# Will this change to a Trainium2 kernel pass its check?

The kernel runs 3 model parts in a row (pythia410, gru, glmedge) on the 8 cores of one Trainium2 chip. It is written with Tile and Bass and kept as a source tree under src/, which a build step joins into one file. The check builds it, runs it in the instruction-level simulator with the race detector on, and compares the outputs with a reference. The source before the change passes.

## The change

~~~diff
--- a/src/common/exchange.py
+++ b/src/common/exchange.py
@@ -11,7 +11,8 @@
         g, (turn, i) = self.pool.eng, divmod(self.k, self.depth)
         self.k += 1
         self.pool.wait(*after)
-        ins = g.remote_dma_broadcast_einops(dst, src, remote_sem=self.arrive[i], local_sem=self.sent[i], **how)
+        g.remote_dma_broadcast_einops(dst, src, remote_sem=self.arrive[i], local_sem=self.sent[i], **how)
+        self.pool.flag()
         return (self.arrive[i], 16 * (turn + 1)), (self.sent[i], g.remote_dma_broadcast_local_sem_inc * (turn + 1))
     def settle(self, lane):
         inc = self.pool.eng.remote_dma_broadcast_local_sem_inc
--- a/src/common/lanes.py
+++ b/src/common/lanes.py
@@ -1,7 +1,7 @@
 class Lane:
     def __init__(self, tc, eng, name, lanes):
         self.eng, self.sem, self.n, self.base, self.seen, self.last = eng, tc.alloc_semaphore(f"lane_{name}"), 0, 0, {}, -1
-        self.marks, self.lanes = [], lanes
+        self.marks, self.lanes, self.name = [], lanes, name
         lanes[self.sem.num] = self
     def mark(self, ins):
         at = int(ins.ins.name.split("-")[1])
@@ -12,6 +12,10 @@
         self.n += 1
         self.marks.append(at)
         return self.sem, self.n
+    def flag(self):
+        if self.n > self.base:
+            self.wait((self.sem, self.n))
+        return self.mark(self.eng.nop())
     def wait(self, *marks):
         for sem, n in filter(None, marks):
             if self.seen.get(sem.num, 0) < n:
@@ -20,9 +24,8 @@
                     self.eng.wait_ge(sem, n - base)
                 self.seen[sem.num] = n
 class Lanes:
-    def __init__(self, tc, name=""):
+    def __init__(self, tc):
         nc, lanes = tc.nc, {}
         for k, eng in (("pe", nc.tensor), ("act", nc.scalar), ("dve", nc.vector), ("pool", nc.gpsimd), ("sp", nc.sync)):
-            setattr(self, k, Lane(tc, eng, name + k, lanes))
-        self.all = list(lanes.values())
+            setattr(self, k, Lane(tc, eng, k, lanes))
 
--- a/src/common/sections.py
+++ b/src/common/sections.py
@@ -9,21 +9,23 @@
         for i in list(b.instructions)[before.get(b.name, 0):]:
             for pair in re.findall(r"sym_ap\(([\w/]+)\)|@([\w/]+?)_set", str(i)):
                 for n in names.intersection(pair):
-                    key = n, ENGINES[i.engine]
-                    out[key] = max(out.get(key, 0), int(i.name.split("-")[1]))
+                    last = out.setdefault(n, {})
+                    last[ENGINES[i.engine]] = max(last.get(ENGINES[i.engine], 0), int(i.name.split("-")[1]))
     return out
 def close(lanes, nc, before, tensors):
-    for lane in lanes.all:
-        lane.wait((lane.sem, lane.n)) if lane.n > lane.base else None
-        lane.mark(lane.eng.nop())
-    last, done = uses(nc, before, tensors), {}
-    for name in ENGINES.values():
-        lane = getattr(lanes, name)
-        done[lane.sem, lane.n - lane.base] = []
-        for t in tensors:
-            if (t.name, name) in last:
-                at = bisect_left(lane.marks, last[t.name, name]) + 1
-                done.setdefault((lane.sem, at), []).append(t[(slice(None),) * len(t.shape)])
+    work = [lanes.pe, lanes.act, lanes.dve, lanes.pool]
+    for lane in work:
+        lane.flag()
+    last = uses(nc, before, tensors)
+    done = {(lane.sem, lane.n - lane.base): [] for lane in work}
+    for t in tensors:
+        used, ap = last.get(t.name, {}), t[(slice(None),) * len(t.shape)]
+        for lane in work:
+            if lane.name in used:
+                done.setdefault((lane.sem, bisect_left(lane.marks, used[lane.name]) + 1), []).append(ap)
+        if set(used) == {"sp"}:
+            done.setdefault((lanes.pool.sem, 1), []).append(ap)
+    for lane in work:
         lane.base, lane.marks = lane.n, []
     return done
 
--- a/src/glmedge/loads.py
+++ b/src/glmedge/loads.py
@@ -6,16 +6,16 @@
                for a, k in enumerate(("cos", "sin")) for r in range(2)]
 def keys(m, stream, i, q):
     src = i["k_past"].rearrange("b o (s j) e -> s (b o) j e", s=P)[:, 4 * q:4 * q + 4]
-    m.kc_in[q] = stream.load(m.kc[:, q % 2], src, m.kc_free[q % 2])
+    m.kc_in[q] = stream.pieces(m.kc[:, q % 2], src, 1, 2, m.kc_free[q % 2])
 def values(m, stream, i):
     src = i["v_past"].rearrange("b o (s j) e -> s (b o) j e", s=P)
     m.vc_in = stream.pieces(m.vc[:], src, 1, 12)
 def kv_weights(m, stream, i):
     m.wkv_in = [x for a, k in enumerate(("w_k", "w_v"))
-                for x in stream.pieces(m.wkv[:, :, a * P:(a + 1) * P], i[k].rearrange("(k p) c -> p k c", p=P), 1, 2)]
+                for x in stream.pieces(m.wkv[:, :, a * P:(a + 1) * P], i[k].rearrange("(k p) c -> p k c", p=P), 1, 4)]
 def q_weights(m, stream, i, half, *free):
     src, c = i["w_q"].rearrange("(k p) c -> p k c", p=P), slice(256 * half, 256 * half + 256)
     m.wq_in += stream.pieces(m.wq[:, :, c], src[:, :, c], 1, 8, *free)
 def out_weights(m, stream, i, *free):
-    m.wo_in = stream.pieces(m.wo[:], i["w_o"].rearrange("(k p) c -> p k c", p=P), 1, 4, *free)
+    m.wo_in = stream.pieces(m.wo[:], i["w_o"].rearrange("(k p) c -> p k c", p=P), 1, 8, *free)
 
--- a/src/glmedge/prepare.py
+++ b/src/glmedge/prepare.py
@@ -26,7 +26,7 @@
 def keys(L, m, k, ring, q):
     pe, lane = L.pe, L.act if q % 2 else L.dve
     bank = ring.take(pe)
-    pe.wait(m.kc_in[q], k.ready)
+    pe.wait(*m.kc_in[q], k.ready)
     out = bank.bf16(BF16, 8, P)
     for i in range(8):
         ins = turn(pe, out[:, i, :], m.kc[:, q % 2, i // 2, i % 2, :], k.ident)
--- a/src/gru/loads.py
+++ b/src/gru/loads.py
@@ -11,6 +11,6 @@
         src = i[k].rearrange("(k p) c -> p k c", p=P)
         setattr(m, w + "_in", [stream.load(getattr(m, w)[:, :, g, :], src[:, :, bass.ds(pid * P + g * 1024, P)]) for g in range(3)])
 def mlp(m, stream, i):
-    m.wo_in, m.wup_in, m.wdn_in = (stream.pieces(w[:], i[k].rearrange("(k p) c -> p k c", p=P), 1, n)
-                                   for w, k, n in ((m.wo, "w_o", 1), (m.wup, "w_mup", 2), (m.wdn, "w_mdown", 2)))
+    m.wup_in, m.wo_in, m.wdn_in = (stream.pieces(w[:], i[k].rearrange("(k p) c -> p k c", p=P), 1, n)
+                                   for w, k, n in ((m.wup, "w_mup", 4), (m.wo, "w_o", 2), (m.wdn, "w_mdown", 4)))
 
--- a/src/main.py
+++ b/src/main.py
@@ -69,8 +69,7 @@
                     getattr(w.X, n).settle(w.L.pool)
                 w.L.pool.wait(*w.hello)
             w.S.settle(w.L.sp)
-            if rows[0] is w.y0d[0]:
-                w.L.sp.wait((w.L.pe.sem, w.L.pe.n))
+            w.L.sp.wait((w.L.pe.sem, w.L.pe.n))
             done |= close(w.L, tc.nc, before, [*tensors, *rows_all])
         done, rows_in = {}, tc.alloc_semaphore(f"rows_in{len(w.rows_in)}")
         w.rows_in.append(rows_in)
--- a/src/pythia410/up.py
+++ b/src/pythia410/up.py
@@ -13,7 +13,5 @@
         act.wait(m.xT_done[c], m.hid_free[c % 2])
         m.hid_in[c] = act.mark(act.eng.activation(m.hid[:, c % 2, h, :], bank.f32(CH), ACT.Gelu_apprx_tanh, bias=m.bup[:, h:h + 1]))
         bank.free = (m.hid_in[c],)
-        if h == 3 and c < 4:
-            table(L, m, k)
         yield 1.0
 
--- a/src/schedule.py
+++ b/src/schedule.py
@@ -67,8 +67,9 @@
     for c in range(5):
         yield from up(w.L, w.p, w.k, w.ring, c)
 def tables(w):
-    table(w.L, w.p, w.k)
-    yield 0.0
+    while True:
+        table(w.L, w.p, w.k)
+        yield 0.0
 def fillers(w):
     while True:
         warm(w.L, w.ring, 2, w.k.ident[:], w.k.wide[:], w.k.rest)
@@ -114,23 +115,20 @@
     yield from output(L, e, k, ring, w.X, w.Q, w.pid, w.y2d)
 def later_loads(w):
     S, p, g, e = w.S, w.p, w.g, w.e
-    S.longest, S.ahead = 512, 8
     loads.down_weights(p, S, w.pi)
     yield 0.0
+    S.longest, S.ahead = 512, 8
+    S.lane.wait(p.land_in[1])
     loads.columns(p, S, w.pi, w.pid)
     g_loads.recurrent(g, S, w.gi, w.pid)
     yield 0.0
-    for q in range(2):
-        e_loads.keys(e, S, w.ei, q)
-    yield 0.0
+    S.ahead = 2
     g_loads.mlp(g, S, w.gi)
     yield 0.0
-    S.ahead = 3
-    for q in range(2, 6):
+    for q in range(6):
         e_loads.keys(e, S, w.ei, q)
         yield 0.0
         if q == 3:
-            S.lane.wait(*p.recv_in[1], g.h_in[1])
             e_loads.kv_weights(e, S, w.ei)
             e_loads.values(e, S, w.ei)
             yield 0.0
@@ -141,11 +139,11 @@
     e_loads.out_weights(e, S, w.ei, p.xT_done[4])
     yield 0.0
 ORDER = (
-    ("NPNPN FF N TP FF FF UU BB UU O LL BBBB T X",
-     "FF L O BBBB UU B FF UUX LT BFBBFBBBBBB",
-     "F O C BB F BBBB C T X G FF GG UU C BBBB M UU B KK LL BFBBFBBFGBFGGBBB 0",
-     "F C BB F BBBB C X O BBBB 0 G FF GG UU KK C BBBB L UU B 0 BFB0BFB0BFGBFGGBBB",
-     "L F C BB F BBBB C 0 BBBB 0 G FF GG UU C BBBB LLL UU B 1 BFBBFEBBFGB1FGGEBFBBF L"),
+    ("L NPNPN FF N TP FF FF UU BB UU A O L BBBB T X",
+     "FF O BBBB UU B FF UUX LLL A BFBBFBBBBBBT",
+     "F O C BB F BBBB C X UU FF C T UU BBBB G B GG A KK LLL BFBBFBBFGBFGGBBB",),
+    ("0 F C BB F BBBB C 0 M BBBB X O UU FF C UU KK BBBB G B GG A L 0 BFB0BFB0BFGBFGGBBB",),
+    ("LL F C BB F BBBB C 0 BBBB 0 UU FF C UU 1 BBBB G B GG A LL BFBBFEBBFGB1FGGEBFBBF",),
     ("C BB EEE BB 2 BB 1 BB C 1 G GG E 1 BB K E BB K E 2 BB E E BBBB C 1 2 E G GG B 2 E BB",),
     ("BB 2 E 3 BB E BBE B 3 3 E E 3 E 3 2 EEE",),
     ("CCC",),
@@ -154,7 +152,7 @@
 def parts(w):
     chains = dict(P=prepares(w), N=norms(w.L, w.p, w.k, w.ring), F=fronts(w), U=ups(w), X=spreads(w), B=backs(w), C=close(w), T=late_sends(w), O=others(w), G=gru_steps(w), W=fillers(w), A=tables(w),
                   M=g_prepare.mlp(w.L, w.g, w.v, w.ring), K=glm_keys(w), E=glm(w), L=later_loads(w))
-    rows = (w.y0d[0:3], 512), ([w.y0d[3], *w.y1d[0:2]], 512), ([w.y1d[2], w.y2d], 4096), ([w.y0d[4]], 4096), ([w.y1d[3]], 4096)
+    rows = ([w.y0d[0]], 512), ([w.y0d[1]], 512), ([w.y0d[2], w.y1d[0]], 512), ([w.y0d[3], w.y1d[1]], 512), ([w.y1d[2], w.y2d], 4096), ([w.y0d[4]], 4096), ([w.y1d[3]], 4096)
     chains |= {str(n): gru_rows(w, n) for n in range(len(GROUPS))}
     begin(w)
     for lines, done in zip(ORDER, rows, strict=True):
~~~

## Review

The diff rewrites close() in src/common/sections.py and adds Lane.flag, called after each remote_dma_broadcast_einops in src/common/exchange.py and for four lanes in close(). This look opens src/main.py, whose hunk changes the wait before close, from line 20: how are sections opened and closed, and what does the returned dictionary of marks and tensors feed?

~~~text
$ cat -n src/main.py | sed -n '20,99p'
20	from src.pythia410 import plan as p_plan
21	CHANNELS = dict(xhat=5, part=4, odd=4, state=2, x1=2, hid=2, yg=1, mix=1)
22	def input_shard_spec():
23	    return p_config.spec() | g_config.spec() | e_config.spec()
24	def tile_stack_pythia410_gru_glmedge_kernel(tc, ins, outs):
25	    nc = tc.nc
26	    w = SimpleNamespace(L=None, rows_in=[])
27	    w.pi, w.gi, w.ei = ({n.removeprefix(c): a for n, a in ins.items() if n.startswith(c)} for c in (p_config.N, g_config.N, e_config.N))
28	    w.rows_of = {}
29	    w.y0d = [block(nc, w, 0, outs[0][256 * c:256 * c + 256, :]) for c in range(5)]
30	    w.y1d = [block(nc, w, 1, outs[1][64 * a:64 * b, :]) for a, b in g_config.GROUPS]
31	    w.y2d = block(nc, w, 2, outs[2][:, :])
32	    base = -(-nc.sbuf_base // 32) * 32
33	    with nc.sbuf_tensor("arena", [P, SIZE // 2], BF16), ExitStack() as stack:
34	        A = Arena(nc, base)
35	        fixed, at = A.table("k", consts.table() + vector_table(), 0)
36	        w.k = SimpleNamespace(**fixed)
37	        w.p, _, at = p_plan.place(A, at)
38	        w.g, at = g_plan.place(A, at)
39	        w.e, at = e_plan.place(A, at)
40	        print("arena end", at, "of", SIZE)
41	        banks = all_banks(nc, stack)
42	        w.ring, w.g.bank = Ring(banks[0:7]), banks[7]
43	        tensors = [r.t for r in banks] + [t for m in (w.k, w.p, w.g, w.e) for t in vars(m).values() if hasattr(t, "manual_sbuf_range")]
44	        store(tc, w, schedule.parts(w), tensors)
45	def block(nc, w, n, dst):
46	    d = nc.dram_tensor(f"rows_{len(w.rows_of)}_of_{n}", list(dst.shape), BF16)
47	    w.rows_of[d.name] = dst
48	    return d
49	def start(tc, w):
50	    w.L = L = Lanes(tc)
51	    w.S, w.Q = Stream(tc, L.sp, "w", 16), Stream(tc, L.act, "v", 12)
52	    w.X = SimpleNamespace(**{n: Channel(tc, L, n, d) for n, d in CHANNELS.items()}, first=ToFirst(tc, L, "first", len(schedule.ORDER), ("y0", "y1", "y1b", "y2")))
53	    w.v = Vectors(w.k)
54	    schedule.first_loads(w)
55	    w.pid = tc.nc.partition_id()
56	    w.hello = hello(tc, L)
57	    consts.make(L, w.k)
58	def store(tc, w, parts, tensors):
59	    rows_all, more = (*w.y0d, *w.y1d, w.y2d), True
60	    while more:
61	        done, before = {}, lengths(tc.nc)
62	        with tc.tile_critical(done=done):
63	            if w.L is None:
64	                start(tc, w)
65	            rows, longest = next(parts)
66	            more = rows[-1] is not w.y1d[-1]
67	            if not more:
68	                for n in CHANNELS:
69	                    getattr(w.X, n).settle(w.L.pool)
70	                w.L.pool.wait(*w.hello)
71	            w.S.settle(w.L.sp)
72	            if rows[0] is w.y0d[0]:
73	                w.L.sp.wait((w.L.pe.sem, w.L.pe.n))
74	            done |= close(w.L, tc.nc, before, [*tensors, *rows_all])
75	        done, rows_in = {}, tc.alloc_semaphore(f"rows_in{len(w.rows_in)}")
76	        w.rows_in.append(rows_in)
77	        with tc.tile_critical(done=done):
78	            w.L.sp.wait(*w.p.rows_sent, *w.g.rows_sent, *w.e.y2_sent)
79	            w.Q.settle(w.L.sp)
80	            w.X.first.settle()
81	            sp = w.L.sp.eng
82	            sp.clobber_nop([sp.lower_ap(d[:, :]) for d in rows])
83	            sp.nop().then_inc(rows_in, 1)
84	            done[rows_in, 1] = [d[:, :] for d in rows]
85	        with tc.If(w.pid == 0):
86	            for n, d in enumerate(rows):
87	                queue = tc.nc.sync if more or n % 2 == 0 else tc.nc.scalar
88	                queue.dma_start(out=w.rows_of[d.name], in_=d[:, :], max_dma_last_dim=longest)
~~~

Lines 58 to 88 of src/main.py show that each pass of store() opens two sections, that close() fills done for the first of them, and that line 78 makes the sp lane wait on the rows_sent and y2_sent marks in the second. The hazard: flag() and the changed done keys. This look reads sections.py around the hunk: what is uses() and what are begin-side helpers?

~~~text
$ cat -n src/common/sections.py | sed -n '1,40p'
1	import re
2	from bisect import bisect_left
3	from src.common.names import ENGINES
4	def lengths(nc):
5	    return {b.name: len(b.instructions) for b in nc.m.functions[0].blocks}
6	def uses(nc, before, tensors):
7	    out, names = {}, {t.name for t in tensors}
8	    for b in nc.m.functions[0].blocks:
9	        for i in list(b.instructions)[before.get(b.name, 0):]:
10	            for pair in re.findall(r"sym_ap\(([\w/]+)\)|@([\w/]+?)_set", str(i)):
11	                for n in names.intersection(pair):
12	                    key = n, ENGINES[i.engine]
13	                    out[key] = max(out.get(key, 0), int(i.name.split("-")[1]))
14	    return out
15	def close(lanes, nc, before, tensors):
16	    for lane in lanes.all:
17	        lane.wait((lane.sem, lane.n)) if lane.n > lane.base else None
18	        lane.mark(lane.eng.nop())
19	    last, done = uses(nc, before, tensors), {}
20	    for name in ENGINES.values():
21	        lane = getattr(lanes, name)
22	        done[lane.sem, lane.n - lane.base] = []
23	        for t in tensors:
24	            if (t.name, name) in last:
25	                at = bisect_left(lane.marks, last[t.name, name]) + 1
26	                done.setdefault((lane.sem, at), []).append(t[(slice(None),) * len(t.shape)])
27	        lane.base, lane.marks = lane.n, []
28	    return done
~~~

These lines raise the question of marks and bases, since the diff adds flag() to Lane and drops lanes.all. This look reads src/common/lanes.py in full: how does wait subtract the base, and what does a wait on a mark of an earlier section do?

~~~text
$ cat -n src/common/lanes.py | sed -n '1,40p'
1	class Lane:
2	    def __init__(self, tc, eng, name, lanes):
3	        self.eng, self.sem, self.n, self.base, self.seen, self.last = eng, tc.alloc_semaphore(f"lane_{name}"), 0, 0, {}, -1
4	        self.marks, self.lanes = [], lanes
5	        lanes[self.sem.num] = self
6	    def mark(self, ins):
7	        at = int(ins.ins.name.split("-")[1])
8	        if at <= self.last:
9	            raise ValueError(f"{ins.ins.name} is marked behind I-{self.last}")
10	        self.last = at
11	        ins.then_inc(self.sem, 1)
12	        self.n += 1
13	        self.marks.append(at)
14	        return self.sem, self.n
15	    def wait(self, *marks):
16	        for sem, n in filter(None, marks):
17	            if self.seen.get(sem.num, 0) < n:
18	                base = self.lanes[sem.num].base if sem.num in self.lanes else 0
19	                if n > base:
20	                    self.eng.wait_ge(sem, n - base)
21	                self.seen[sem.num] = n
22	class Lanes:
23	    def __init__(self, tc, name=""):
24	        nc, lanes = tc.nc, {}
25	        for k, eng in (("pe", nc.tensor), ("act", nc.scalar), ("dve", nc.vector), ("pool", nc.gpsimd), ("sp", nc.sync)):
26	            setattr(self, k, Lane(tc, eng, name + k, lanes))
27	        self.all = list(lanes.values())
~~~

lanes.py lines 15 to 21 skip a wait on a mark at or below base and subtract base otherwise, so the values passed to wait_ge count from the lane's base; close() at lines 16 to 18 joined and marked sp too, and the change omits sp. Open hazard: a reuse not ordered after sp. How does the library treat done and resets in tile_critical?

~~~text
$ grep -rnE 'tile_critical|critical.*(done|clear|reset)|(done|clear|reset).*critical' lib/concourse
(library or docs, not printed)
~~~

The same lines leave open where marks are made on the sp lane and where pool marks follow broadcasts, since flag() adds a wait for the pool marks made so far in the section. Where in src/ are pool, sp, Lanes, table(, land_in and recv_in used?

~~~text
$ grep -rnE 'sp\.mark|lanes\.sp|L\.sp|lanes\.all|Lanes\(|L\.pool|pool\.mark|table\(|land_in|late_ready|recv_in' src
src/main.py:35:        fixed, at = A.table("k", consts.table() + vector_table(), 0)
src/main.py:50:    w.L = L = Lanes(tc)
src/main.py:51:    w.S, w.Q = Stream(tc, L.sp, "w", 16), Stream(tc, L.act, "v", 12)
src/main.py:69:                    getattr(w.X, n).settle(w.L.pool)
src/main.py:70:                w.L.pool.wait(*w.hello)
src/main.py:71:            w.S.settle(w.L.sp)
src/main.py:73:                w.L.sp.wait((w.L.pe.sem, w.L.pe.n))
src/main.py:78:            w.L.sp.wait(*w.p.rows_sent, *w.g.rows_sent, *w.e.y2_sent)
src/main.py:79:            w.Q.settle(w.L.sp)
src/main.py:81:            sp = w.L.sp.eng
src/gru/plan.py:4:def table():
src/gru/plan.py:13:    t, end = arena.table("g", table(), at)
src/schedule.py:31:    table(L, p, k)
src/schedule.py:70:    table(w.L, w.p, w.k)
src/schedule.py:86:        send(w.p, w.X, c, w.p.land_in.get(c - 1), *(w.p.recv_in[0] if c == 4 else ()))
src/schedule.py:133:            S.lane.wait(*p.recv_in[1], g.h_in[1])
src/common/arena.py:18:    def table(self, prefix, rows, at, life=(0, 9)):
src/common/sections.py:16:    for lane in lanes.all:
src/common/consts.py:2:def table():
src/common/consts.py:5:    pool = L.pool
src/common/consts.py:7:    pool.wait(pool.mark(g.memset(k.ident[:], 0.0)))
src/common/consts.py:10:    k.ready = pool.mark(g.memset(k.ones[:], 1.0))
src/common/consts.py:12:    pool = L.pool
src/common/consts.py:14:    a = pool.mark(g.memset(k.mask[:], 0.0)), pool.mark(g.memset(k.wide[:], 0.0))
src/common/consts.py:19:    k.rest = pool.mark(ins)
src/common/vectors.py:4:def table():
src/common/norms.py:4:    dve, pool, n = L.dve, L.pool, v.shape[0]
src/common/norms.py:7:    return pool.mark(pool.eng.tensor_tensor(col, col, k.power[0:n, :], op=ALU.pow))
src/common/point.py:7:        self.pool, self.sp, self.section, self.open = lanes.pool, lanes.sp, 0, 0
src/pythia410/down.py:5:    m.recv_in[c] = [None] * 2
src/pythia410/down.py:22:                m.recv_in[c][j], m.part_sent[j] = X.part.swap(m.recv[:, :, ts], m.part[:, :, ts], "R p S t -> S p R t", m.part_in[c], m.xg_in.get(2 * c - 2 + j))
src/pythia410/total.py:11:        pe.wait(m.recv_in[c][j])
src/pythia410/rope.py:9:    x = pool.mark(ins)
src/pythia410/rope.py:12:    return pool.mark(g.tensor_tensor(m.qb[:, j, :, 8:16], m.m4[:, j, 2], m.m4[:, j, 3], op=ALU.add))
src/pythia410/plan.py:17:    f, mid = arena.table("p", front(), at, (0, 4))
src/pythia410/plan.py:18:    b, end = arena.table("p", back(), mid, (0, 5))
src/pythia410/plan.py:23:    m.xh_in, m.xh_done, m.x_in, m.xs_in, m.land_in, m.xT_in, m.xT_done, m.vec_in = {}, {}, {}, {}, {}, {0: [None] * 2}, {}, {}
src/pythia410/plan.py:26:    m.part_in, m.part_sent, m.mix_in, m.recv_in, m.y_read, m.rows_sent, m.xg_in = {}, [None] * 2, {}, {}, None, (), {}
src/pythia410/ln.py:51:    m.land_in[c], _ = X.xhat.gather(m.land[:, c % 3], m.xs[:, c - 1], "R p k t -> S p R k t", m.xs_in[c], *after)
src/pythia410/ln.py:54:    dve.wait(m.land_in[c], m.xT_done.get(c - 2))
(53 lines in all)
~~~

The grep over lib/concourse showed tile_critical declared at lib/concourse/tile_rust.pyi line 849, and the grep over src/ printed pool marks in src/pythia410/rope.py and a gather in ln.py, but did not show the reset rule. What does tile_critical promise for done semaphores, entry order and clearing?

~~~text
$ cat -n lib/concourse/tile_rust.pyi | sed -n '849,925p'
(library or docs, not printed)
~~~

The stub at lib/concourse/tile_rust.pyi lines 849 to 855 gives the signature without the semantics, so the reset rule stays open. Since close() now leaves the sp lane out of done, this look asks docs what done= promises: who waits for each pair, when semaphores are cleared, and what a missing engine means.

~~~text
$ grep -rnE 'done=|done` |`done|tile_critical' docs
(library or docs, not printed)
~~~

The grep pointed to docs/trainium-docs/programming-models/02-tile.md lines 118 to 160: the values are relative to the entry of the section, and for a tile listed with more than one key every one of its values has to be reached. Since sp-only tensors are now keyed to pool value 1, what must the kernel itself order under done=, and what covers sp?

~~~text
$ cat -n docs/trainium-docs/programming-models/02-tile.md | sed -n '118,170p'
(library or docs, not printed)
~~~

02-tile.md lines 149 to 170 showed that Tile adds the count at entry of a listed semaphore to the body's own wait_ge, and that code after the section waits for the value of a listed tile where it depends on how the body used that tile, but the order inside the body is the kernel's duty. From the ORDER hunk: what do schedule.py lines 60 to 137 wait on, before the deleted recv_in wait?

~~~text
$ cat -n src/schedule.py | sed -n '60,139p'
60	        yield from qkv(L, p, k, ring, c)
61	        for t in (2 * c, 2 * c + 1):
62	            yield from attend.peaks(L, p, k, ring, t)
63	def spreads(w):
64	    for c in range(1, 5):
65	        yield from spread(w.L, w.p, c)
66	def ups(w):
67	    for c in range(5):
68	        yield from up(w.L, w.p, w.k, w.ring, c)
69	def tables(w):
70	    table(w.L, w.p, w.k)
71	    yield 0.0
72	def fillers(w):
73	    while True:
74	        warm(w.L, w.ring, 2, w.k.ident[:], w.k.wide[:], w.k.rest)
75	        yield 0.5
76	def backs(w):
77	    L, p, k, ring = w.L, w.p, w.k, w.ring
78	    for c in range(5):
79	        for stage in (attend.shift, attend.weights, attend.mix):
80	            for t in (2 * c, 2 * c + 1):
81	                yield from stage(L, p, k, ring, t)
82	        yield from attend.turn_mix(L, p, k, ring, c)
83	        yield from down(L, p, ring, w.X, c)
84	def late_sends(w):
85	    for c in range(1, 5):
86	        send(w.p, w.X, c, w.p.land_in.get(c - 1), *(w.p.recv_in[0] if c == 4 else ()))
87	        yield 0.0
88	def close(w):
89	    for c in range(5):
90	        yield from total(w.L, w.p, w.k, w.ring, w.X, w.Q, c, w.y0d)
91	def gru_steps(w):
92	    for s in range(8):
93	        yield from steps.drive(w.L, w.g, w.p.xg, w.p.xg_in, s)
94	        yield from steps.step(w.L, w.g, w.v, w.X, s)
95	def gru_rows(w, n):
96	    L, g, k, ring = w.L, w.g, w.k, w.ring
97	    yield from g_mlp.project(L, g, w.v, ring, w.X, w.p.odd, *GROUPS[n])
98	    yield from g_mlp.center(L, g, k, ring, *GROUPS[n])
99	    yield from g_mlp.widen(L, g, k, ring, w.X, *GROUPS[n])
100	    yield from g_mlp.narrow(L, g, k, ring, w.X, w.Q, w.y1d[n], *GROUPS[n])
101	    if n == 0:
102	        yield from g_mlp.first(L, g, k, ring, w.X, w.e.yg[:])
103	def glm_keys(w):
104	    for q in range(6):
105	        yield from e_prepare.keys(w.L, w.e, w.k, w.ring, q)
106	def glm(w):
107	    L, e, k, ring = w.L, w.e, w.k, w.ring
108	    yield from e_project.rms(L, e, w.v, k, ring, w.pid, w.g.yg_in)
109	    yield from e_project.project(L, e, ring)
110	    yield from e_project.rotate(L, e, k, ring)
111	    yield from e_attend.scores(L, e, k, ring)
112	    yield from e_attend.soft(L, e, k, ring)
113	    yield from e_attend.mix(L, e, ring, w.X)
114	    yield from output(L, e, k, ring, w.X, w.Q, w.pid, w.y2d)
115	def later_loads(w):
116	    S, p, g, e = w.S, w.p, w.g, w.e
117	    S.longest, S.ahead = 512, 8
118	    loads.down_weights(p, S, w.pi)
119	    yield 0.0
120	    loads.columns(p, S, w.pi, w.pid)
121	    g_loads.recurrent(g, S, w.gi, w.pid)
122	    yield 0.0
123	    for q in range(2):
124	        e_loads.keys(e, S, w.ei, q)
125	    yield 0.0
126	    g_loads.mlp(g, S, w.gi)
127	    yield 0.0
128	    S.ahead = 3
129	    for q in range(2, 6):
130	        e_loads.keys(e, S, w.ei, q)
131	        yield 0.0
132	        if q == 3:
133	            S.lane.wait(*p.recv_in[1], g.h_in[1])
134	            e_loads.kv_weights(e, S, w.ei)
135	            e_loads.values(e, S, w.ei)
136	            yield 0.0
137	            e_loads.q_weights(e, S, w.ei, 0, *p.xT_in[4], p.xT_done[3])
138	            yield 0.0
139	    e_loads.q_weights(e, S, w.ei, 1)
~~~

schedule.py lines 115 to 139 showed the load order and the recv_in wait before kv_weights, which the diff removes. Line 70 calls table(), which the diff moves from up.py into looping A steps. What does table() write and wait for? And who waits for pool marks? This prints src/pythia410/qkv.py entire.

~~~text
$ grep -rnE . src/pythia410/qkv.py
1:from src.common.names import ALU, BF16, P
2:from src.common.pe import chain, turn
3:from src.pythia410.config import KT
4:from src.pythia410.rope import rope
5:def qkv(L, m, k, ring, c):
6:    pe, act, dve = L.pe, L.act, L.dve
7:    add, ready = dve.eng.tensor_tensor, []
8:    for j in range(2):
9:        t = 2 * c + j
10:        bank = ring.take(pe)
11:        pe.wait(m.xT_in[c][j], *m.wqkv_ready)
12:        a = pe.mark(chain(pe, bank.f32(3, P), [(m.xT[c % 2][:, i, j * P:(j + 1) * P], m.wqkv[:, :, i, :]) for i in range(KT)]))
13:        s = bank.f32(6, 64)
14:        dve.wait(a, m.qb_free[j], m.bqkv_in)
15:        r = dve.mark(add(m.fr[:, j], s[:, 0:4, 0:16], m.bqkv[:, 0:4, 0:16], op=ALU.add))
16:        q = dve.mark(add(m.qb[:, j, :, 16:64], s[:, 0:4, 16:64], m.bqkv[:, 0:4, 16:64], op=ALU.add))
17:        m.v_in[t] = dve.mark(add(m.va[:, t, :, 0:64], s[:, 4:6, :], m.bqkv[:, 4:6, :], op=ALU.add))
18:        bank.free = (m.v_in[t],)
19:        ready.append((q, rope(L.pool, m, t, j, r)))
20:        yield 1.5
21:    for j in range(2):
22:        t = 2 * c + j
23:        bank = ring.take(pe)
24:        pe.wait(*ready[j])
25:        tq, ts = bank.bf16(BF16, 2, P), slice(t * P, (t + 1) * P)
26:        for i in range(2):
27:            ins = turn(pe, tq[:, i, :], m.qb[:, j, 2 * i:2 * i + 2, :].rearrange("p h e -> p (h e)"), k.ident)
28:        m.qb_free[j] = b = pe.mark(ins)
29:        act.wait(b, m.zeros_in)
30:        dve.wait(b, m.zeros_in)
31:        m.qk_in[t] = (act.mark(act.eng.copy(m.qk[0:64, 0:4:2, ts], tq[0:64])), dve.mark(dve.eng.tensor_copy(m.qk[64:P, 1:4:2, ts], tq[64:P])))
32:        bank.free = m.qk_in[t]
33:        yield 0.13
~~~

qkv.py lines 11 to 31 showed pe waiting on the rope marks of the pool lane; flag() waits for earlier pool marks before its nop, so those counts stay ordered. Still open: the removed recv_in and h_in wait before wkv and vc. Which memory do wkv and vc take, with what life?

~~~text
$ grep -rnE 'life|wkv|wdn|h_in\b.*=|recv=|\brecv\b.*\[|"vc"|vc=|def table\(L|activation\(.*(table|k\.)|mid\b|\bend\b.*at' src
src/main.py:40:        print("arena end", at, "of", SIZE)
src/gru/mlp.py:63:    pe.wait(m.x1_in[s0], k.ready, *m.wdn_in)
src/gru/mlp.py:69:        a = pe.mark(chain(pe, out[j], [(hg[:, i // 2, i % 2 * n + at:i % 2 * n + at + rows], m.wdn[:, i, :]) for i in range(2 * KT)], first=False, last=(j == 0)))
src/gru/plan.py:7:            ("wdn", (P, 2 * KT, P), BF16), ("bh", (P, 2), F32), ("h0", (B, 9, P), BF16), ("hT", (P, STEPS + 1, KT, B), BF16),
src/gru/plan.py:13:    t, end = arena.table("g", table(), at)
src/gru/plan.py:15:    m.bank_free, m.sent, m.state_in, m.th_free, m.h_in = None, [None] * 2, None, None, {}
src/gru/steps.py:36:    m.h_in[s + 1], m.sent[s % 2] = X.state.gather(m.hT[:, s + 1], m.mine[:, s % 2, :], "R p t -> S p R t", out)
src/gru/prepare.py:10:    m.bh_in = dve.mark(ins)
src/gru/prepare.py:19:    m.h_in[0] = dve.mark(dve.eng.tensor_copy(m.hT[:, 0], out[:, 0:8, :]))
src/gru/loads.py:14:    m.wo_in, m.wup_in, m.wdn_in = (stream.pieces(w[:], i[k].rearrange("(k p) c -> p k c", p=P), 1, n)
src/gru/loads.py:15:                                   for w, k, n in ((m.wo, "w_o", 1), (m.wup, "w_mup", 2), (m.wdn, "w_mdown", 2)))
src/common/arena.py:7:    def place(self, name, shape, dtype, at, life):
src/common/arena.py:12:            if at < hi and lo < at + size and first <= life[1] and life[0] <= last:
src/common/arena.py:14:        self.regions.append((name, at, at + size, life))
src/common/arena.py:18:    def table(self, prefix, rows, at, life=(0, 9)):
src/common/arena.py:21:            out[name] = self.place(f"{prefix}_{name}", shape, dtype, at, own[0] if own else life)
src/pythia410/down.py:11:            pe.wait(m.mixT_in[c], m.hid_in[c], *m.wdn_in)
src/pythia410/down.py:14:                ins = chain(pe, s[:, a, :], [(m.wo[:, cols], m.mixT[:, r, ts])] + [(m.wdn[:, i, cols], m.hid[:, r, i, ts]) for i in range(4)])
src/pythia410/down.py:22:                m.recv_in[c][j], m.part_sent[j] = X.part.swap(m.recv[:, :, ts], m.part[:, :, ts], "R p S t -> S p R t", m.part_in[c], m.xg_in.get(2 * c - 2 + j))
src/pythia410/total.py:12:        a = pe.mark(chain(pe, s, [(k.ident[:], m.recv[:, i, ts]) for i in range(CORES)], first=False))
src/pythia410/plan.py:10:            ("wdn", (P, 4, D), BF16), ("wo", (P, D), BF16), ("qk", (P, 4, T), BF16), ("va", (P, NT, 2, 65), BF16),
src/pythia410/plan.py:17:    f, mid = arena.table("p", front(), at, (0, 4))
src/pythia410/plan.py:18:    b, end = arena.table("p", back(), mid, (0, 5))
src/pythia410/plan.py:19:    b["csr"] = arena.place("p_csr", (NT, 2, 1024), BF16, at=arena.at("p_part"), life=(0, 0))
src/pythia410/plan.py:20:    b["xin"] = arena.place("p_xin", (P, 3, D), BF16, at=arena.at("p_pT"), life=(0, 0))
src/pythia410/plan.py:23:    m.xh_in, m.xh_done, m.x_in, m.xs_in, m.land_in, m.xT_in, m.xT_done, m.vec_in = {}, {}, {}, {}, {}, {0: [None] * 2}, {}, {}
src/pythia410/plan.py:27:    return m, mid, end
src/pythia410/ln.py:15:    m.xh_in[j] = dve.mark(e.tensor_scalar(x, x, m.mv[:, j, 0:1], m.rs[:, j:j + 1], op0=ALU.subtract, op1=ALU.mult))
src/pythia410/up.py:4:def table(L, m, k):
src/pythia410/up.py:6:    L.act.eng.activation(m.idle[:], k.ones[:, 0:1], ACT.Exp)
src/pythia410/up.py:14:        m.hid_in[c] = act.mark(act.eng.activation(m.hid[:, c % 2, h, :], bank.f32(CH), ACT.Gelu_apprx_tanh, bias=m.bup[:, h:h + 1]))
src/pythia410/loads.py:21:    m.wdn_in = [stream.load(m.wo[:], i["w_o"][:, :]), *stream.pieces(m.wdn[:], i["w_down"].rearrange("(p k) c -> p k c", p=P), 1, 4)]
src/glmedge/project.py:14:    m.h_in = dve.mark(ins)
src/glmedge/project.py:27:        w = m.wkv[:, :, (c - 4) * P:(c - 3) * P] if c > 3 else m.wq[:, :, c * P:(c + 1) * P]
src/glmedge/project.py:28:        pe.wait(m.h_in, *(m.wkv_in if c > 3 else m.wq_in))
src/glmedge/plan.py:6:    return [("wkv", (P, KT, 256), BF16), ("kT", (P, B, 2, P), BF16), ("vc", (P, B, 2, P), BF16), ("kc", (P, 2, 4, 2, P), BF16, (0, 3)), ("csb", (P, 2), BF16),
src/glmedge/plan.py:14:    t, end = arena.table("e", early(), at)
src/glmedge/loads.py:14:    m.wkv_in = [x for a, k in enumerate(("w_k", "w_v"))
src/glmedge/loads.py:15:                for x in stream.pieces(m.wkv[:, :, a * P:(a + 1) * P], i[k].rearrange("(k p) c -> p k c", p=P), 1, 2)]
~~~

src/pythia410/plan.py lines 19 and 20 place p_csr and p_xin, with life (0, 0), at the addresses of p_part and p_pT; the complete address of wkv was not shown. Last open item: the second section group of ORDER now traces two steps of chain 0 before M, and the diff reorders the gru wo and wup loads. Where do src/gru files yield, wait and consume what M prepares?

~~~text
$ grep -rnE 'def |yield|wup|wo_in|pe\.wait|(up|bu|gu|cb|bup|ub)[a-z_]* = ' src/gru
src/gru/config.py:7:def spec():
src/gru/mlp.py:5:def project(L, m, v, ring, X, odd, s0, s1):
src/gru/mlp.py:8:    pe.wait(m.h_in[s1], *m.wo_in)
src/gru/mlp.py:18:    yield 8 * (0.004 + n * 0.00047)
src/gru/mlp.py:19:def center(L, m, k, ring, s0, s1):
src/gru/mlp.py:22:    pe.wait(m.xa_in, k.rest)
src/gru/mlp.py:32:    yield 8 * (0.004 + n * 0.00047)
src/gru/mlp.py:33:def widen(L, m, k, ring, X, s0, s1):
src/gru/mlp.py:36:    pe.wait(*m.c_in, *m.wup_ready)
src/gru/mlp.py:39:        ins = chain(pe, out[:, u, :], [(m.wup[:, i, u * P:(u + 1) * P], m.cc[:, i, 0:n]) for i in range(KT)])
src/gru/mlp.py:41:    yield 16 * (0.004 + n * 0.00047)
src/gru/mlp.py:42:    pe.wait(m.sq_in)
src/gru/mlp.py:43:    root, r = yield from inverse_root(L, k, ring, [m.sq[:, i, :] for i in range(KT)], n, EPS, m.rs)
src/gru/mlp.py:57:    yield n * 0.0022
src/gru/mlp.py:58:def narrow(L, m, k, ring, X, Q, y1d, s0, s1):
src/gru/mlp.py:63:    pe.wait(m.x1_in[s0], k.ready, *m.wdn_in)
src/gru/mlp.py:67:    pe.wait(arrived)
src/gru/mlp.py:78:    yield len(blocks) * 16 * 0.066
src/gru/mlp.py:79:def first(L, m, k, ring, X, yg):
src/gru/mlp.py:82:    pe.wait(m.y1_in)
src/gru/mlp.py:89:    yield 0.07
src/gru/plan.py:4:def table():
src/gru/plan.py:6:    return [("win", (P, KT, 3, P), BF16), ("wbk", (P, KT, 3, P), BF16), ("wo", (P, KT, P), BF16), ("wup", (P, KT, 2 * P), BF16),
src/gru/plan.py:12:def place(arena, at):
src/gru/steps.py:3:def drive(L, m, xg, xg_in, s):
src/gru/steps.py:5:    pe.wait(m.bank_free, *m.win_in, xg_in[s])
src/gru/steps.py:9:    yield 0.8
src/gru/steps.py:10:def step(L, m, v, X, s):
src/gru/steps.py:13:    pe.wait(m.h_in[s], *m.wbk_in)
src/gru/steps.py:18:    yield 0.8
src/gru/steps.py:37:    yield 0.0
src/gru/prepare.py:5:def state(L, m, v, k, ring):
src/gru/prepare.py:12:    pe.wait(k.ready, *m.h0_in)
src/gru/prepare.py:21:    yield 0.6
src/gru/prepare.py:22:def mlp(L, m, v, ring):
src/gru/prepare.py:25:    pe.wait(v.ready, *m.wup_in)
src/gru/prepare.py:28:        ins = chain(pe, out[:, u:u + 1], [(m.wup[:, i, u * P:(u + 1) * P], v.bf16("g_b_m", i)) for i in range(KT)])
src/gru/prepare.py:32:    m.wup_ready = fold(L, [m.wup[:, j, :] for j in range(KT)], v.f32("g_g_m", 0, KT), a, v.ready)
src/gru/prepare.py:33:    yield 0.5
src/gru/loads.py:2:def vectors(v, stream, i, pid):
(44 lines in all)
~~~

The grep answered the M question: project and center are the first two steps, and wup_ready is first awaited in widen, the third, after M. The allocation grep showed no second life range on wkv, though offsets were not printed. Remaining question: does the check agree that the remaining orders hold?

## Verdict

1. The change adds a pool flag after each broadcast, drops sp from done, keys sp-only tensors to pool value 1, splits the sections, reorders loads and moves table().
2. Lane counts: flag waits for earlier pool marks before its nop, so the rope mark awaited at qkv.py line 24 is raised before that of a later flag nop. For a listed semaphore, Tile raises the value in the body's own wait_ge by the count that the semaphore had when the section was entered (02-tile.md line 157), and the lane clears nothing.
3. A skipped wait on an old mark (lanes.py lines 18 to 20) relies on Tile's waits for listed tensors (listed at sections.py line 26; 02-tile.md line 153). Each working lane keeps its own last-use key.
4. An sp-only tensor counts as finished at pool value 1, which may come before sp is done with it; this is the weightiest risk. Stream marks lie outside lanes, so readers such as mlp.py lines 8 and 63 keep real waits. S.settle was not read; that part stays open, likely harmless.
5. The removed recv_in and h_in wait: wkv, vc and kT carry the default life, and arena.place takes a life for each region. wkv likely has its own bytes; the wait likely paced traffic.
6. Key loads 2 and 3 follow KK in ORDER, and 4 and 5 follow the next KK.
7. M precedes the third step of chain 0, widen, which waits for wup_ready (mlp.py line 36).
8. table() writes m.idle on act (up.py line 6). Readers of idle and the semaphore budget were not traced. Likely outcome: it passes.

Forecast: passes.

## The check

~~~text
tile_stack_pythia410_gru_glmedge.py: 40 modules, 1407 lines
Relative error of output 0 in the simulator: 3.566e-03
Relative error of output 1 in the simulator: 4.822e-03
Relative error of output 2 in the simulator: 5.893e-03
1 passed
~~~

## What the pass rests on

The check passed, with relative errors of 3.566e-03, 4.822e-03 and 5.893e-03. The wait inside flag() in src/common/lanes.py now stands between earlier pool operations and a nop that raises the same semaphore. This look opens src/common/exchange.py: does the broadcast method itself already wait for those pool marks?

~~~text
$ cat -n src/common/exchange.py | sed -n '1,50p'
1	class Channel:
2	    def __init__(self, tc, lanes, name, depth=2):
3	        self.pool, self.depth, self.k = lanes.pool, depth, 0
4	        self.arrive = [tc.alloc_semaphore(f"{name}_arrive{i}") for i in range(depth)]
5	        self.sent = [tc.alloc_semaphore(f"{name}_sent{i}") for i in range(depth)]
6	    def gather(self, dst, src, pattern, *after):
7	        return self._send(dst, src, dict(repeat=pattern), after)
8	    def swap(self, dst, src, pattern, *after):
9	        return self._send(dst, src, dict(rearrange=pattern), after)
10	    def _send(self, dst, src, how, after):
11	        g, (turn, i) = self.pool.eng, divmod(self.k, self.depth)
12	        self.k += 1
13	        self.pool.wait(*after)
14	        g.remote_dma_broadcast_einops(dst, src, remote_sem=self.arrive[i], local_sem=self.sent[i], **how)
15	        self.pool.flag()
16	        return (self.arrive[i], 16 * (turn + 1)), (self.sent[i], g.remote_dma_broadcast_local_sem_inc * (turn + 1))
17	    def settle(self, lane):
18	        inc = self.pool.eng.remote_dma_broadcast_local_sem_inc
19	        for i in range(min(self.k, self.depth)):
20	            turns = (self.k - i - 1) // self.depth + 1
21	            lane.wait((self.sent[i], inc * turns), (self.arrive[i], 16 * turns))
22	def hello(tc, lanes):
23	    heard, told = tc.alloc_semaphore("hello"), tc.alloc_semaphore("hello_told")
24	    ins = lanes.pool.eng.remote_sem_update_broadcast(heard, told)
25	    return (heard, ins.ins.remote_sem_inc()), (told, ins.ins.local_sem_inc())
~~~

The earlier listing showed rope marks in src/pythia410/rope.py at lines 9 and 12. Which pool operations can still be running when a broadcast and its nop follow them?

~~~text
$ cat -n src/pythia410/rope.py | sed -n '1,14p'
1	from src.common.names import ALU, P
2	def rope(pool, m, t, j, ready):
3	    g = pool.eng
4	    lo, hi = m.fr[:, j, :, 0:8], m.fr[:, j, :, 8:16]
5	    cos, sin = (m.cs[:, a, :, t].unsqueeze(1).to_broadcast([P, 4, 8]) for a in (0, 1))
6	    pool.wait(ready, m.cs_in)
7	    for a, (u, w) in enumerate(((lo, cos), (hi, sin), (hi, cos), (lo, sin))):
8	        ins = g.tensor_tensor(m.m4[:, j, a], u, w, op=ALU.mult)
9	    x = pool.mark(ins)
10	    pool.wait(x)
11	    g.tensor_tensor(m.qb[:, j, :, 0:8], m.m4[:, j, 0], m.m4[:, j, 1], op=ALU.subtract)
12	    return pool.mark(g.tensor_tensor(m.qb[:, j, :, 8:16], m.m4[:, j, 2], m.m4[:, j, 3], op=ALU.add))
~~~

exchange.py lines 13 to 15 wait for the marks in after, then broadcast, then call flag; rope.py line 12 returns an increment with no wait on pool behind it. So the wait in flag() is likely what orders the two increments there. What does the check report when that wait is gone?

The wait in Lane.flag holds the pool nop until the last marked pool operation has raised the lane semaphore. Without it the nop behind a broadcast (exchange.py lines 14 and 15) can raise the semaphore while the rope's tensor_tensor at rope.py line 12 is still in flight. The wait of pe at qkv.py line 24 could then be met by the nop instead of the rope, and the same holds for closing nops on the other lanes. The race detector should name a SemaphoreRace on a lane semaphore, likely lane_pool.

~~~diff
--- a/src/common/lanes.py
+++ b/src/common/lanes.py
@@ -13,8 +13,6 @@
         self.marks.append(at)
         return self.sem, self.n
     def flag(self):
-        if self.n > self.base:
-            self.wait((self.sem, self.n))
         return self.mark(self.eng.nop())
     def wait(self, *marks):
         for sem, n in filter(None, marks):
~~~

The build succeeds and the simulator's race detector stops with a SemaphoreRace on a lane semaphore, likely lane_pool, where a nop's increment is unordered with that of an earlier marked operation.

~~~text
tile_stack_pythia410_gru_glmedge.py: 40 modules, 1405 lines
E   concourse.bass_interp.WorkerRaceCondition: Worker process crashed during simulation: 1 (exit code 1), 2 (exit code 1), 3 (exit code 1), 4 (exit code 1), 5 (exit code 1), 6 (exit code 1), 7 (exit code 1), 8 (exit code 1)
E   Worker 1 raised bass_rust.SemaphoreRace: Pool (I-467) increments semaphore 104:lane_pool from 13 to 14 and is not ordered after PE (I-538)'s wait for it >= 13, which can be met by Pool (I-449) (incremented it to 13) and also by this update: on hardware the wait may pass after either.
E   (The other workers' errors are in this exception's `raised`, and on stderr.)
1 failed
~~~

## Why

The changed kernel passes with a wait in Lane.flag (src/common/lanes.py): if the lane has marks in the section, it waits for its own latest count before its nop raises the same semaphore. Removing that wait brought a SemaphoreRace: Pool's I-467 raised lane_pool from 13 to 14, unordered with PE's wait for at least 13, which either I-449 or I-467 could meet. The message names no source line, and the runs do not isolate which call of flag matters. Nor do they isolate the pool key for tensors used by sp alone or the removed recv_in wait. In these versions, nops that raise a lane semaphore held where a lane with marks in the section first waited for its own count, and the version without that wait in flag raced.

Read before the verdict: src/main.py:20-99, src/common/sections.py:1-40, src/common/lanes.py:1-40, lib/concourse/tile_rust.pyi:849-925, docs/trainium-docs/programming-models/02-tile.md:118-170, src/schedule.py:60-139.
